# Will this change to a Trainium2 kernel pass its check?

The kernel runs 3 model parts in a row (ditxl, bertb, codegen350) on the 8 cores of one Trainium2 chip. It is written with Tile and Bass and kept as a source tree under src/, which a build step joins into one file. The check builds it, runs it in the instruction-level simulator with the race detector on, and compares the outputs with a reference. The source before the change passes.

## The change

~~~diff
--- a/src/bertb/config.py
+++ b/src/bertb/config.py
@@ -9,5 +9,5 @@
 B_V, B_O, G_A, B_A, B_DOWN, G_M, B_M, B_Q, B_K = 0, 6, 12, 18, 24, 30, 36, 42, 44
 C_GA, C_BA, C_UP, C_DOWN, ROWS = 46, 54, 62, 66, 74
 BROWS, WQKV, WO = 18, 20, 23
-WUP, WDN = (24, 25, 26, 27), (28, 30, 31, 32)
+WUP, WDN = (24, 25, 26, 27), (28, 29, 30, 32)
 
--- a/src/codegen350/config.py
+++ b/src/codegen350/config.py
@@ -5,5 +5,5 @@
 EPS = 1e-5
 PIECE = 24
 GROUP = 8
-KEYS = (34, 35, 29, 33)
+KEYS = (34, 35, 31, 33)
 
--- a/src/common/sems.py
+++ b/src/common/sems.py
@@ -1,6 +1,6 @@
 from src.common.stream import NAMES as STREAM
 DITXL = (
-    "w_q w_v b1_pe b1_dve rows_m rows_1 rows_d co_pe co_dve md_pe md_act md_dve md_h md_ha x_m1 x_m2 sd_st sd_ag sd_act ln_nm ln_ev ln_evd ln_tp qk_pe qk_act qk_dve qv_pe qv_act qt_pe qt_act qt_dve own_pe own_dve "
+    "w_q w_v b1_pe b1_dve rows_m rows_1 rows_d co_pe co_dve md_pe md_act md_dve md_h md_ha x_m1 x_m2 sd_st sd_ag sd_act ln_nm ln_ev ln_tp qk_pe qk_act qk_dve qv_pe qv_act qt_pe qt_act qt_dve own_pe own_dve "
     "x_mix0 x_mix1 op_pe op_dve op_act x_h2_00 x_h2_01 x_h2_02 x_h2_10 x_h2_11 x_h2_12 up_pe up_act dn_pe dn_dve "
     "x_ff_00 x_ff_01 x_ff_02 x_ff_10 x_ff_11 x_ff_12 rd_pe rd_dve "
     "ro_pe ro_act x_y0_0 x_y0_1"
--- a/src/ditxl/ln1.py
+++ b/src/ditxl/ln1.py
@@ -3,7 +3,7 @@
 from src.ditxl.stats import moments, rstd
 def scale(k, j):
     t, s, dve = k.t, k.s, k.dve
-    dve.wait_ge(s.sd_act, 2 * j + 2)
+    dve.wait_ge(s.sd_act, 2 * (j // 2) + 2)
     if j >= 3:
         dve.wait_ge(s.ln_tp, j - 2)
     dve.tensor_scalar(t.d_xh[:, j % 3, :], t.d_x[:, j, :], t.d_mv[:, j, 0:1], t.d_rs[:, j : j + 1], ALU.subtract, ALU.mult).then_inc(s.ln_nm, 1)
@@ -12,31 +12,31 @@
     pe.wait_ge(s.ln_nm, j + 1)
     if j >= 2:
         pe.wait_ge(s.ln_ev, j - 1)
-        pe.wait_ge(s.ln_evd, j - 1)
     slot, xh = k.bank(3 * (j % 2), 3), t.d_xh[:, j % 3, :]
     for f in range(c.KC):
         last = pe.matmul(slot[:, 128 * f : 128 * f + 128], xh[:, 128 * f : 128 * f + 128], t.ident[:], start=True, stop=True)
     last.then_inc(s.ln_tp, 1)
 def empty(k, j):
-    t, s, act, dve = k.t, k.s, k.act, k.dve
+    t, s, act = k.t, k.s, k.act
     slot = k.bank(3 * (j % 2), 3)[:, : 128 * c.KC].rearrange("p (f n) -> p f n", n=128)
     out = t.d_xT[:, :, 128 * j : 128 * j + 128]
     act.wait_ge(s.ln_tp, j + 1)
-    act.copy(out[:, 0:4, :], slot[:, 0:4, :])
-    act.copy(out[:, 8, :], slot[:, 8, :]).then_inc(s.ln_ev, 1)
-    dve.wait_ge(s.ln_tp, j + 1)
-    dve.tensor_copy(out[:, 4:8, :], slot[:, 4:8, :]).then_inc(s.ln_evd, 1)
+    act.copy(out, slot).then_inc(s.ln_ev, 1)
 def ln1(k, first, total):
-    moments(k, 0), rstd(k, 0)
-    first()
-    moments(k, 1), rstd(k, 1)
+    for j in range(4):
+        moments(k, j)
+        if j == 0:
+            first()
+    rstd(k, 0), rstd(k, 1)
+    scale(k, 0), scale(k, 1)
+    moments(k, 4), moments(k, 5)
     for j in range(c.NT):
-        scale(k, j), turn(k, j)
-        if j + 2 < c.NT:
-            moments(k, j + 2), rstd(k, j + 2)
-        if j:
-            empty(k, j - 1)
-        if j == c.NT - 2:
+        turn(k, j)
+        if j >= 2:
+            scale(k, j)
+        empty(k, j)
+        if j == 1:
+            rstd(k, 2)
+        if j == 3:
             total()
-    empty(k, c.NT - 1)
 
--- a/src/ditxl/mod.py
+++ b/src/ditxl/mod.py
@@ -65,10 +65,8 @@
     t, s, dve, act = k.t, k.s, k.dve, k.act
     dve.wait_ge(s.md_dve, 7)
     dve.wait_ge(s.ln_ev, c.NT)
-    dve.wait_ge(s.ln_evd, c.NT)
     act.wait_ge(s.md_dve, 7)
     act.wait_ge(s.ln_ev, c.NT)
-    act.wait_ge(s.ln_evd, c.NT)
     for j in range(c.KC):
         sc, sh = t.d_sc1[:, j : j + 1], t.d_sh1[:, j : j + 1]
         if j % 3 == 2:
--- a/src/ditxl/stats.py
+++ b/src/ditxl/stats.py
@@ -10,13 +10,13 @@
         dve.bn_stats(t.d_st[:, j, b, :], t.d_x[:, j, 384 * b : 384 * b + 384]).then_inc(s.sd_st, 1)
     dve.wait_ge(s.sd_st, 3 * j + 3)
     dve.bn_aggr(t.d_mv[:, j, :], t.d_st[:, j, :, :]).then_inc(s.sd_ag, 1)
-def rstd(k, j):
+def rstd(k, p):
     t, s, act = k.t, k.s, k.act
-    out = t.d_rs[:, j : j + 1]
-    if j == 0:
+    out = t.d_rs[:, 2 * p : 2 * p + 2]
+    if p == 0:
         act.wait_ge(s.su_pool, IDENT + 3)
-    act.wait_ge(s.sd_ag, j + 1)
-    act.activation(out, t.d_mv[:, j, 1:2], ACT.Ln, bias=t.eps6[:]).then_inc(s.sd_act, 1)
-    act.wait_ge(s.sd_act, 2 * j + 1)
+    act.wait_ge(s.sd_ag, 2 * p + 2)
+    act.activation(out, t.d_mv[:, 2 * p : 2 * p + 2, 1], ACT.Ln, bias=t.eps6[:]).then_inc(s.sd_act, 1)
+    act.wait_ge(s.sd_act, 2 * p + 1)
     act.activation(out, out, ACT.Exp, scale=-0.5).then_inc(s.sd_act, 1)
 
--- a/src/schedule.py
+++ b/src/schedule.py
@@ -76,6 +76,7 @@
     down.residual(k, 1)
     for p in range(3):
         down.total(k, 1, p)
+    k.pool.wait_ge(k.s.x_hand_c, exchange.RECV)
     out.rows(k, 0), out.rows(k, 1)
     rot.rotation(k, 5)
     k.pe.wait_ge(k.s.bd_act, 5)
@@ -123,11 +124,10 @@
         k.dve.memset(t.c_nm[:], 0.0).then_inc(s.end, 1)
         exchange.wait_rank0(k.sp, [s.x_y1_0], 1, s.sent1, s.own1)
         k.sp.nop().then_inc(s.got1, 1)
-    store((k.outs[1][:, :], k.y1[:, :]))
     with tc.tile_critical(name="sum", done={(s.end2, 1): used(SUM) + [k.psum[:]]}):
         cff.finish(k)
         k.sp.wait_ge(s.x_out, exchange.RECV)
         k.sp.nop().then_inc(s.end2, 1)
         k.pool.wait_ge(s.sent, 16 * exchange.SENT)
-    store((k.outs[2].rearrange("t (r f) -> t r f", r=8), t.c_y[:]))
+    store((k.outs[2].rearrange("t (r f) -> t r f", r=8), t.c_y[:]), (k.outs[1][:, :], k.y1[:, :]))
 
--- a/src/stream_order.py
+++ b/src/stream_order.py
@@ -15,13 +15,13 @@
     wait(s.at_pv, 2)
     b.up(k, 2)
     wait(s.x_h2_02, RECV)
-    b.up(k, 3), b.down(k, 0), g.keys(k, 2)
+    b.up(k, 3)
     wait(s.x_hand1, RECV)
     wait(s.op_pe, 10)
-    b.down(k, 1), b.down(k, 2)
-    wait(s.x_bmix, RECV)
+    b.down(k, 0), b.down(k, 1), b.down(k, 2), g.keys(k, 2)
     wait(s.rd_pe, 3)
     b.down(k, 3)
+    wait(s.x_bmix, RECV)
     g.keys(k, 3), g.keys(k, 0)
     wait(s.bo_pe, 3)
     g.qkv(k)
@@ -36,4 +36,5 @@
     wait(s.rd_pe, 6)
     wait(s.sent_ff, 96)
     g.values(k, 2), g.values(k, 3), g.out(k)
+    wait(s.late_v, 96)
 
~~~

## Review

The change touches weight piece slots, layer-norm 1 of ditxl, statistics, stores and the stream order. This look is to find the full stream order and which waits stand in it before the change.

~~~text
$ cat -n src/stream_order.py | sed -n '1,60p'
1	from src.bertb import load as b
2	from src.codegen350 import load as g
3	from src.common.exchange import RECV
4	from src.ditxl import load as d
5	def before_codegen(k):
6	    s, wait = k.s, k.sp.wait_ge
7	    d.first(k)
8	    d.rows(k)
9	    d.second(k)
10	    b.rows(k)
11	    b.first(k)
12	    g.rows(k)
13	    b.up(k, 0), b.up(k, 1)
14	    wait(s.x_mix0, RECV)
15	    wait(s.at_pv, 2)
16	    b.up(k, 2)
17	    wait(s.x_h2_02, RECV)
18	    b.up(k, 3), b.down(k, 0), g.keys(k, 2)
19	    wait(s.x_hand1, RECV)
20	    wait(s.op_pe, 10)
21	    b.down(k, 1), b.down(k, 2)
22	    wait(s.x_bmix, RECV)
23	    wait(s.rd_pe, 3)
24	    b.down(k, 3)
25	    g.keys(k, 3), g.keys(k, 0)
26	    wait(s.bo_pe, 3)
27	    g.qkv(k)
28	    wait(s.up_pe, 10)
29	    wait(s.dn_pe, 18)
30	    g.keys(k, 1)
31	    wait(s.bu_pe, 3)
32	    g.ff(k)
33	    wait(s.x_hand_c, RECV)
34	    wait(s.bd_pe, 2)
35	    g.values(k, 0), g.values(k, 1)
36	    wait(s.rd_pe, 6)
37	    wait(s.sent_ff, 96)
38	    g.values(k, 2), g.values(k, 3), g.out(k)
~~~

The stream order stands in src/stream_order.py lines 7 to 38, with waits on x_mix0, at_pv, x_h2_02, x_hand1, op_pe, x_bmix, rd_pe and others. This look asks in what order the engines run the parts.

~~~text
$ cat -n src/schedule.py | sed -n '1,80p'
1	from concourse import mybir
2	from src.bertb import ff, qkv as bqkv
3	from src.bertb import heads as bheads
4	from src.bertb import oproj as boproj
5	from src.bertb import out as bout
6	from src.codegen350 import ff as cff
7	from src.codegen350 import keys, rot, scores
8	from src.codegen350 import qkv as cqkv
9	from src import stream_order as stream
10	from src.codegen350.load import LATE
11	from src.plan import FIRST, LAST, SUM
12	from src.common import exchange, setup
13	from src.common.warm import warm
14	from src.ditxl import columns, down, heads, ln1, load, mod, oproj, out, own, qkv, up
15	BF, ACT = mybir.dt.bfloat16, mybir.ActivationFunctionType
16	def start(k):
17	    k.act.preload_act_table_set("exp_and_others")
18	    setup.constants(k)
19	    load.early(k)
20	    qkv.fixed(k)
21	    mod.silu(k, 7)
22	    k.act.preload_act_table_set("natural_log_exp_and_others")
23	    columns.first_biases(k, 6)
24	    ln1.ln1(k, lambda: mod.first(k, 7), lambda: mod.first_total(k, 7))
25	    mod.apply_first(k)
26	def ditxl(k):
27	    heads.run(k)
28	    mod.second_total(k, 0)
29	    oproj.send_mix(k)
30	    warm(k, 6, 6)
31	    own.own_rows(k, 2)
32	    bqkv.columns(k, 6)
33	    warm(k, 7, 5)
34	    oproj.project(k, 0), oproj.ln2_start(k, 0), oproj.ln2_end(k, 0), oproj.send_h2(k, 0)
35	    oproj.project(k, 1)
36	    up.up(k, 0, 0)
37	    oproj.ln2_start(k, 1)
38	    up.up(k, 0, 1)
39	    oproj.ln2_end(k, 1), oproj.send_h2(k, 1)
40	    k.act.preload_act_table(ACT.Gelu_apprx_tanh)
41	    up.up(k, 0, 2)
42	    down.residual(k, 0)
43	    down.down(k, 0, 0, 9)
44	    down.total(k, 0, 0), bqkv.hand_over(k, 0)
45	    up.up(k, 1, 0)
46	    down.total(k, 0, 1), bqkv.hand_over(k, 1)
47	    down.total(k, 0, 2)
48	    up.up(k, 1, 1), up.up(k, 1, 2)
49	    k.act.preload_act_table_set("natural_log_exp_and_others")
50	def bertb(k):
51	    bqkv.fixed(k)
52	    boproj.residual(k)
53	    bqkv.products(k), bqkv.empty(k)
54	    bheads.run(k)
55	    boproj.send_mix(k, 8)
56	    down.down(k, 1, 0, 5)
57	    k.pe.wait_ge(k.s.at_mix, 8)
58	    keys.turns(k, 0, (0, 4, 5))
59	    keys.turned(k, k.pe, 3)
60	    boproj.project(k)
61	    down.down(k, 1, 5, 7)
62	    boproj.ln_start(k)
63	    down.down(k, 1, 7, 9)
64	    boproj.ln_end(k)
65	    k.act.preload_act_table(ACT.Gelu_apprx_tanh)
66	    ff.up(k), ff.residual(k)
67	    k.act.preload_act_table_set("natural_log_exp_and_others")
68	    keys.turns(k, 3, (0, 6, 7))
69	    ff.down(k)
70	    rot.ranks(k), rot.masks(k)
71	    keys.turned(k, k.pe, 6)
72	    ff.ln(k)
73	    cqkv.hand_over(k)
74	    k.pe.wait_ge(k.s.bd_act, 5)
75	    warm(k, 7, 4)
76	    down.residual(k, 1)
77	    for p in range(3):
78	        down.total(k, 1, p)
79	    out.rows(k, 0), out.rows(k, 1)
80	    rot.rotation(k, 5)
~~~

This look asks how src/codegen350/load.py places and loads keys, values and the feed forward pieces.

~~~text
$ cat -n src/codegen350/load.py | sed -n '1,80p'
1	from src.common.stream import issue
2	from src.codegen350 import config as c
3	def rows(k):
4	    t, sp, g = k.t, k.sp, lambda n: k.ins["codegen350_" + n]
5	    for dst, src in ((t.c_cs[:, 0, :], g("cos")[:, :]), (t.c_cs[:, 1, :], g("sin")[:, :]), (t.c_bdn[:], g("b_down").rearrange("(a d) -> a d", a=1))):
6	        sp.dma_start(dst, src).then_inc(k.s.rows_c, 16)
7	def piece(k, name, i, tile):
8	    src = k.ins["codegen350_" + name][c.PIECE * i : c.PIECE * (i + 1)]
9	    return tile[:], src.rearrange("b h (p two) e -> (h p) b (two e)", two=2)
10	def keys(k, i):
11	    issue(k, c.KEYS[i], [piece(k, "k_past", i, (k.t.c_k0, k.t.c_k1, k.t.c_k2, k.t.c_k3)[i])])
12	LATE = {"late_q": 48, "late_f": 32, "late_v": 96}
13	def qkv(k):
14	    for i, n in enumerate("qkv"):
15	        k.sp.dma_start(k.t.c_wqkv[:, i], k.ins["codegen350_w_" + n].rearrange("(k p) n -> p k n", p=128)).then_inc(k.s.late_q, 16)
16	def ff(k):
17	    for n in ("up", "down"):
18	        dst = k.t.c_wup if n == "up" else k.t.c_wdn
19	        k.sp.dma_start(dst[:], k.ins["codegen350_w_" + n].rearrange("(k p) n -> p k n", p=128)).then_inc(k.s.late_f, 16)
20	def values(k, i):
21	    k.sp.dma_start(*piece(k, "v_past", i, (k.t.c_v0, k.t.c_v1, k.t.c_v2, k.t.c_v3)[i])).then_inc(k.s.late_v, 16)
22	def out(k):
23	    src = k.ins["codegen350_w_o"].rearrange("(h e) n -> e h n", h=2)
24	    for i in range(2):
25	        k.sp.dma_start(k.t.c_wo[64 * i : 64 * i + 64], src).then_inc(k.s.late_v, 16)
~~~

In new order b.down 3 (load 32) is issued before the wait on x_bmix; loads are 27, 28, 29, 30, 31, 32, 33, 34, 35 in issue order. Hazards: the memory of that piece against readers that x_bmix covered, ring counts, ln1 banks and d_xh order, and the pool wait before out.rows. This look asks what src/plan.py overlays on it.

~~~text
$ cat -n src/plan.py | sed -n '1,70p'
1	from concourse import mybir
2	from src.common.arena import BASE, END, run
3	from src.bertb import plan as b
4	from src.codegen350 import plan as c
5	from src.ditxl import plan as d
6	BF, F32 = mybir.dt.bfloat16, mybir.dt.float32
7	f, z = "load", "cout"
8	CONST, at = run(
9	    0,
10	    ("ident", [128, 128], BF, f, z), ("ones", [128, 128], BF, f, z), ("ident_f", [128, 128], F32, f, z), ("eps6", [128, 1], F32, f, z), ("eps5", [128, 1], F32, f, z),
11	)
12	D_COLS, at = d.columns(at)
13	B_COLS, at = b.columns(at)
14	C_CONSTS, EARLY_AT = c.consts(at)
15	EARLY, MIDDLE_AT = d.early(EARLY_AT)
16	D_FF, b_ff_at = d.ff(EARLY_AT)
17	B_FF, k0_at = b.ff(b_ff_at)
18	K0, k0_end = c.key(k0_at, 0, "oproj")
19	B_ROUND0, _ = b.over_round0(EARLY_AT)
20	C_RECEIVED, _ = c.received(EARLY_AT + 2 * 6912)
21	V01, v01_end = c.values(EARLY_AT, (0, 1))
22	V23, values_end = c.values(EARLY_AT + 3 * 6912, (2, 3), c.LAST)
23	C_VALUES = C_RECEIVED + V01 + V23
24	C_WEIGHTS, weights_end = c.weights(b_ff_at)
25	MIDDLE, ROWS_AT = d.middle(MIDDLE_AT)
26	ff_at = MIDDLE_AT + 20736
27	B_OVER_WO, over_wo_end = b.over_wo(MIDDLE_AT)
28	B_OVER_FF, k1_at = b.over_ff(ff_at)
29	K1, k1_end = c.key(k1_at, 1, "boproj")
30	ROWS, FIRST_AT = d.rows(ROWS_AT)
31	B_ACTS, acts_end = b.acts(ROWS_AT)
32	B_FIRST, k2_at = b.first(FIRST_AT)
33	C_WQKV, _ = c.wqkv(FIRST_AT)
34	C_ACTS, c_acts_end = c.acts(FIRST_AT + 13824)
35	K2, k3_at = c.key(k2_at, 2, "load")
36	K3, end = c.key(k3_at, 3, "load")
37	PLAN = CONST + D_COLS + B_COLS + C_CONSTS + EARLY + D_FF + B_FF + C_VALUES + C_WEIGHTS + MIDDLE + B_ROUND0 + B_OVER_WO + B_OVER_FF
38	PLAN += C_WQKV + ROWS + B_ACTS + B_FIRST + C_ACTS + K0 + K1 + K2 + K3
39	FREE = END - BASE - end
40	assert v01_end <= EARLY_AT + 2 * 6912 and values_end <= b_ff_at and k0_end <= MIDDLE_AT and weights_end <= k0_at and over_wo_end <= ff_at and k1_end <= ROWS_AT
41	assert c_acts_end <= k2_at and acts_end <= FIRST_AT, (c_acts_end - k2_at, acts_end - FIRST_AT)
42	assert FREE >= 0, FREE
43	BEFORE = {"c_row", "c_cs", "c_one", "c_csc", "c_swap", "c_rot"}
44	BOTH = {"c_rot4", "c_hrow", "c_first", "c_fr", "c_bdn", "c_p", "c_k0", "c_k1", "c_k2", "c_k3", "c_ya", "c_nm"}
45	SUM = {"c_part", "c_pr", "c_blk", "c_y", "ident"}
46	LAST = {n for n, *_ in C_CONSTS + C_VALUES + C_WEIGHTS + C_WQKV + C_ACTS + K0 + K1 + K2 + K3 if n not in BEFORE | SUM} | {"c_part"} | {"ident", "ones", "eps5", "b_cols", "b_y", "b_out"}
47	FIRST = {n for n, *_ in PLAN if not n.startswith("c_")} - {"b_out"} | BEFORE | BOTH
~~~

This look asks what src/ditxl/plan.py gives as sizes of the tiles and whose lifetime each has.

~~~text
$ cat -n src/ditxl/plan.py | sed -n '1,60p'
1	from concourse import mybir
2	from src.common.arena import run
3	from src.ditxl.config import D, E, KC, L, M1, M2, NT, ROWS, T
4	BF, F32 = mybir.dt.bfloat16, mybir.dt.float32
5	def columns(at):
6	    col = [128, KC]
7	    return run(
8	        at,
9	        ("d_rows", [ROWS, 128], BF, "load", "ln1"), ("d_cols", [128, ROWS], F32, "ln1", "nout"), ("d_bm", [128, M2], F32, "ln1", "attn"),
10	        ("d_rows1", [M1, 128], BF, "load", "ln1"), ("d_b1", [128, M1], F32, "ln1", "ln1"), ("d_cond", [2, 128], BF, "load", "ln1"), ("d_cc", [128, 2], F32, "ln1", "ln1"),
11	        ("d_th", [128, 2], F32, "ln1", "ln1"), ("d_half", [128, 2], F32, "ln1", "ln1"), ("d_silu", [128, 2], BF, "ln1", "attn"),
12	        ("d_m1", [128, M1], F32, "ln1", "ln1"), ("d_m1r", [M1, 128], F32, "ln1", "ln1"),
13	        ("d_sh1", col, F32, "ln1", "qkv"), ("d_sc1", col, F32, "ln1", "qkv"),
14	        ("d_m2", [128, M2], F32, "qkv", "attn"), ("d_m2r", [M2, 128], F32, "qkv", "attn"),
15	        ("d_mod", [128, 4, KC], F32, "attn", "nout"), ("d_mbo", col, F32, "attn", "oproj"), ("d_mbd", col, F32, "attn", "nout"),
16	        ("d_st", [128, NT, 3, 6], F32, "ln1", "ln1"), ("d_mv", [128, NT, 2], F32, "ln1", "ln1"), ("d_rs", [128, NT], F32, "ln1", "ln1"),
17	        ("d_nmax", [128, 2 * NT], BF, "attn", "attn"), ("d_rec", [128, NT, 1], F32, "attn", "attn"),
18	    )
19	def early(at):
20	    x, at = run(at, ("d_x", [128, NT, D], BF, "load", "ln1"), ("d_xh", [128, 3, D], BF, "ln1", "ln1"))
21	    p, _ = run(x[0][3], ("d_pT", [128, 2, NT, T], BF, "attn", "attn"))
22	    qk, _ = run(x[0][3], ("d_qk", [128, NT, 288], BF, "qkv", "qkv"))
23	    xt, at = run(at, ("d_xT", [128, KC, T], BF, "ln1", "ln1"), ("d_wm1", [128, 128 * M1], BF, "load", "ln1"), ("d_wm1b", [16, 128 * M1], BF, "load", "ln1"))
24	    w, _ = run(xt[0][3], ("d_wm2", [128, 128 * M2], BF, "qkv", "attn"), ("d_wm2b", [16, 128 * M2], BF, "qkv", "attn"))
25	    rest, at = run(
26	        at,
27	        ("d_hT", [128, KC, T], BF, "ln1", "qkv"), ("d_wqkv", [128, 3, KC, 144], BF, "load", "qkv"),
28	        *((f"d_{n}T{h}", [128, T], BF, "load", "attn") for n in "qk" for h in range(2)), ("d_vA", [128, NT, 2, E + 1], BF, "load", "attn"),
29	    )
30	    return x + p + qk + xt + w + rest, at
31	def middle(at):
32	    return run(at, ("d_wo", [128, KC, D], BF, "load", "oproj"), ("d_wup", [128, KC, 576], BF, "load", "battn"), ("d_wdn", [128, 5, D], BF, "load", "nout"))
33	def rows(at):
34	    ch, f = [128, 2, KC, L], "oproj"
35	    first, mid = run(
36	        at,
37	        ("d_mix", [128, NT, 144], BF, "attn", "attn"), ("d_mr", [L, 2, 8, 144], BF, "load", f), ("d_xo", [2 * L, D], BF, "load", f),
38	        ("d_xb", ch, F32, "attn", f), ("d_mT", ch, BF, f, f), ("d_rb", ch, BF, f, f), ("d_c", ch, BF, f, f),
39	        ("d_sq", ch, BF, f, f), ("d_rstd", [128, 2, L], F32, f, f), ("d_t", ch, BF, f, f),
40	    )
41	    blocks, _ = run(mid, ("d_m1a", [M1, 8, 128], F32, "load", "ln1"), ("d_m2a", [M2, 8, 128], F32, "load", "attn"))
42	    last, end = run(
43	        mid,
44	        ("d_h2", ch, BF, f, "upn"), ("d_out", [L, 2, D], BF, "upn", "nout"), ("d_r", ch, F32, f, "nout"), ("d_y", ch, BF, "dnc", "boproj"),
45	    )
46	    return first + blocks + last, end
47	def ff(at):
48	    every, got = [128, 8, KC, L], ("oproj", "nout")
49	    return run(
50	        at,
51	        ("d_h2a0", every, BF, "oproj", "upn"), ("d_pr0", every, BF, "oproj", "upn"), ("d_h2a1", every, BF, "oproj", "battn"),
52	        ("d_hid", [128, 5, 384], BF, "upc", "dnn"), ("d_part", every, BF, "dnc", "nout"), ("d_pr1", every, BF, *got),
53	    )
~~~

This look asks how issue in src/common/stream.py picks a queue semaphore for each load number and what it waits for first.

~~~text
$ cat -n src/common/stream.py | sed -n '1,50p'
1	RING = 8
2	NAMES = [f"stream{i}" for i in range(RING)]
3	def issue(k, first, loads):
4	    for i, (dst, src) in enumerate(loads, first):
5	        if i >= RING:
6	            k.sp.wait_ge(k.ring[i % RING], 16 * (i // RING))
7	        k.sp.dma_start(dst, src).then_inc(k.ring[i % RING], 16)
8	def issue_by_rank(k, first, count, loads_of):
9	    for i in range(first, first + count):
10	        if i >= RING:
11	            k.sp.wait_ge(k.ring[i % RING], 16 * (i // RING))
12	    for arm in k.sp.switch_core_id(n=128):
13	        for i, (dst, src) in enumerate(loads_of(arm.logical % 8), first):
14	            k.sp.dma_start(dst, src).then_inc(k.ring[i % RING], 16)
~~~

This look asks what the whole of src/ditxl/ln1.py orders between turn, empty and scale before the change.

~~~text
$ cat -n src/ditxl/ln1.py | sed -n '1,45p'
1	from src.common.kernel import ALU, BF
2	from src.ditxl import config as c
3	from src.ditxl.stats import moments, rstd
4	def scale(k, j):
5	    t, s, dve = k.t, k.s, k.dve
6	    dve.wait_ge(s.sd_act, 2 * j + 2)
7	    if j >= 3:
8	        dve.wait_ge(s.ln_tp, j - 2)
9	    dve.tensor_scalar(t.d_xh[:, j % 3, :], t.d_x[:, j, :], t.d_mv[:, j, 0:1], t.d_rs[:, j : j + 1], ALU.subtract, ALU.mult).then_inc(s.ln_nm, 1)
10	def turn(k, j):
11	    t, s, pe = k.t, k.s, k.pe
12	    pe.wait_ge(s.ln_nm, j + 1)
13	    if j >= 2:
14	        pe.wait_ge(s.ln_ev, j - 1)
15	        pe.wait_ge(s.ln_evd, j - 1)
16	    slot, xh = k.bank(3 * (j % 2), 3), t.d_xh[:, j % 3, :]
17	    for f in range(c.KC):
18	        last = pe.matmul(slot[:, 128 * f : 128 * f + 128], xh[:, 128 * f : 128 * f + 128], t.ident[:], start=True, stop=True)
19	    last.then_inc(s.ln_tp, 1)
20	def empty(k, j):
21	    t, s, act, dve = k.t, k.s, k.act, k.dve
22	    slot = k.bank(3 * (j % 2), 3)[:, : 128 * c.KC].rearrange("p (f n) -> p f n", n=128)
23	    out = t.d_xT[:, :, 128 * j : 128 * j + 128]
24	    act.wait_ge(s.ln_tp, j + 1)
25	    act.copy(out[:, 0:4, :], slot[:, 0:4, :])
26	    act.copy(out[:, 8, :], slot[:, 8, :]).then_inc(s.ln_ev, 1)
27	    dve.wait_ge(s.ln_tp, j + 1)
28	    dve.tensor_copy(out[:, 4:8, :], slot[:, 4:8, :]).then_inc(s.ln_evd, 1)
29	def ln1(k, first, total):
30	    moments(k, 0), rstd(k, 0)
31	    first()
32	    moments(k, 1), rstd(k, 1)
33	    for j in range(c.NT):
34	        scale(k, j), turn(k, j)
35	        if j + 2 < c.NT:
36	            moments(k, j + 2), rstd(k, j + 2)
37	        if j:
38	            empty(k, j - 1)
39	        if j == c.NT - 2:
40	            total()
41	    empty(k, c.NT - 1)
~~~

src/ditxl/ln1.py shows that d_xh row reuse waits on ln_tp j-2 and a bank set is reused after ln_ev j-1. This look asks by which numbers src/codegen350/keys.py waits for the key loads.

~~~text
$ cat -n src/codegen350/keys.py | sed -n '1,34p'
1	from src.common.kernel import BF
2	from src.common.stream import RING
3	from src.codegen350 import config as c
4	GROUPS = c.B // c.GROUP
5	def tile(k, b):
6	    t = k.t
7	    return (t.c_k0, t.c_k1, t.c_k2, t.c_k3)[b // c.PIECE], b % c.PIECE
8	def key_t(k, b):
9	    v, i = tile(k, b)
10	    return v[:, i, :]
11	ORDER = (6, 7, 8, 9, 10, 11, 0, 1, 2, 3, 4, 5)
12	def turn(k, r, bank):
13	    s, pe, engine = k.s, k.pe, (k.act, k.dve)[r % 2]
14	    first = c.GROUP * ORDER[r]
15	    v, i = tile(k, first)
16	    if i == 0:
17	        n = c.KEYS[first // c.PIECE]
18	        pe.wait_ge(k.ring[n % RING], 16 * (n // RING + 1))
19	    ps = k.bank(bank, dt=BF)
20	    for b in range(c.GROUP):
21	        last = pe.transpose(ps[:, 128 * b : 128 * b + 128], v[:, i + b, :], k.t.ident[:])
22	    last.then_inc(s.ck_pe, 1)
23	    engine.wait_ge(s.ck_pe, r + 1)
24	    out, src = v[:, i : i + c.GROUP, :], ps.rearrange("p (b n) -> p b n", n=128)
25	    if engine is k.act:
26	        engine.copy(out, src).then_inc(s.ck_act, 1)
27	    else:
28	        engine.tensor_copy(out, src).then_inc(s.ck_dve, 1)
29	def turns(k, first, banks):
30	    for i, bank in enumerate(banks):
31	        turn(k, first + i, bank)
32	def turned(k, engine, n):
33	    engine.wait_ge(k.s.ck_act, (n + 1) // 2)
34	    engine.wait_ge(k.s.ck_dve, n // 2)
~~~

This look asks where src/bertb/plan.py places b_wdn3 and the other pieces and with what lifetimes.

~~~text
$ cat -n src/bertb/plan.py | sed -n '1,34p'
1	from concourse import mybir
2	from src.common.arena import run
3	from src.bertb.config import D, E, FF, HC, KC, L, NT, ROWS, T
4	BF, F32 = mybir.dt.bfloat16, mybir.dt.float32
5	def columns(at):
6	    return run(at, ("b_rows", [ROWS, 128], BF, "load", "qkv"), ("b_cols", [128, ROWS], F32, "qkv", "cout"), ("b_up", [HC, 128], BF, "load", "bup"))
7	UP, DN = [128, KC, 768], [128, 6, D]
8	def first(at):
9	    return run(
10	        at,
11	        ("b_wqkv", [128, 3, KC, 128], BF, "load", "bqkv"), ("b_wo", [128, KC, D], BF, "load", "boproj"), ("b_pT", [128, 2, NT, T], BF, "battn", "battn"),
12	        ("b_wup0", UP, BF, "load", "bup"), ("b_wup1", UP, BF, "load", "bup"),
13	    )
14	def ff(at):
15	    return run(at, ("b_wup2", UP, BF, "oproj", "bup"), ("b_wup3", UP, BF, "oproj", "bup"), ("b_wdn0", DN, BF, "oproj", "bdn"))
16	def over_round0(at):
17	    return run(at, ("b_wdn3", DN, BF, "bqkv", "bdn"))
18	def over_wo(at):
19	    return run(at, ("b_wdn1", DN, BF, "upc", "bdn"), ("b_wdn2", DN, BF, "upc", "bdn"), ("b_out", [L, D], BF, "bout", "bout"))
20	def over_ff(at):
21	    return run(at, ("b_hid", [128, HC, L], BF, "bup", "bdn"), ("b_x1b", [128, KC, L], F32, "boproj", "bdn"))
22	def acts(at):
23	    ch = [128, KC, L]
24	    return run(
25	        at,
26	        ("b_xa", [128, 8, KC, L], BF, "upc", "bqkv"),
27	        *((f"b_{n}{h}", [128, T], BF, "upc", "battn") for n in ("qT", "kT") for h in range(2)),
28	        ("b_vT", [128, T], BF, "bqkv", "bqkv"), ("b_vA", [128, NT, 2, E + 1], BF, "upc", "battn"),
29	        ("b_nmax", [128, 2 * NT], BF, "battn", "battn"), ("b_rec", [128, NT, 1], F32, "battn", "battn"),
30	        ("b_mix", [128, NT, 128], BF, "battn", "battn"), ("b_mr", [L, 8, 128], BF, "upc", "boproj"), ("b_mT", ch, BF, "boproj", "boproj"),
31	        ("b_xb", ch, F32, "bqkv", "boproj"), ("b_r", ch, F32, "boproj", "bdn"), ("b_rb", ch, BF, "boproj", "bdn"), ("b_c", ch, BF, "boproj", "bdn"),
32	        ("b_sq", ch, BF, "boproj", "bdn"), ("b_rstd", [128, L], F32, "boproj", "bdn"), ("b_t", ch, BF, "boproj", "bdn"),
33	        ("b_x1", ch, BF, "boproj", "bdn"), ("b_y", ch, BF, "bdn", "bout"),
34	    )
~~~

This look asks what src/bertb/ff.py waits for before it reads the down pieces.

~~~text
$ cat -n src/bertb/ff.py | sed -n '1,57p'
1	from src.common.kernel import ACT, ALU
2	from src.common.norm_t import Norm, norm
3	from src.common.stream import RING
4	from src.bertb import config as c
5	UP, DOWN, STATS = (1, 2, 3), (4, 5), (6, 7)
6	PER = c.HC // 3
7	def up(k):
8	    t, s, pe, act = k.t, k.s, k.pe, k.act
9	    pe.wait_ge(s.rows_u, 16)
10	    pe.wait_ge(s.dn_dve, 18)
11	    at = lambda q, i: k.bank(UP[q])[:, c.L * i : c.L * i + c.L]
12	    for q in range(3):
13	        for i in range(PER):
14	            m = PER * q + i
15	            pe.matmul(at(q, i), t.b_up[:], t.ident[: c.HC, m : m + 1].to_broadcast([c.HC, c.L]), start=i == 0, stop=False, skip_group_check=True)
16	    for q in range(3):
17	        for i in range(PER):
18	            m = PER * q + i
19	            if m % 6 == 0:
20	                n = c.WUP[m // 6]
21	                w = (t.b_wup0, t.b_wup1, t.b_wup2, t.b_wup3)[m // 6]
22	                pe.wait_ge(k.ring[n % RING], 16 * (n // RING + 1))
23	            for j in range(c.KC):
24	                if m == 0:
25	                    pe.wait_ge(s.bo_dve, 7 + j)
26	                last = pe.matmul(at(q, i), w[:, j, 128 * (m % 6) : 128 * (m % 6) + 128], t.b_x1[:, j, :], start=False, stop=j == c.KC - 1, skip_group_check=True)
27	        last.then_inc(s.bu_pe, 1)
28	        act.wait_ge(s.bu_pe, q + 1)
29	        act.activation(t.b_hid[:, PER * q : PER * q + PER, :], k.bank(UP[q])[:, : PER * c.L].rearrange("p (m l) -> p m l", l=c.L), ACT.Gelu_apprx_tanh).then_inc(s.bu_act, 1)
30	def residual(k):
31	    t, s, dve = k.t, k.s, k.dve
32	    dve.wait_ge(s.bo_dve, 12)
33	    dve.tensor_tensor(t.b_x1b[:], t.b_x1[:], t.b_cols[:, c.B_DOWN : c.B_DOWN + 6].unsqueeze(2).to_broadcast([128, c.KC, c.L]), ALU.add).then_inc(s.bd_dve, 1)
34	def down(k):
35	    t, s, pe, dve = k.t, k.s, k.pe, k.dve
36	    for q in range(3):
37	        pe.wait_ge(s.bu_act, q + 1)
38	        for n in ((0, 1), (2,), (3,))[q]:
39	            n = c.WDN[n]
40	            pe.wait_ge(k.ring[n % RING], 16 * (n // RING + 1))
41	        for f in range(c.KC):
42	            out = k.bank(DOWN[f // 3])[:, c.L * (f % 3) : c.L * (f % 3) + c.L]
43	            for j in range(PER * q, PER * q + PER):
44	                w = (t.b_wdn0, t.b_wdn1, t.b_wdn2, t.b_wdn3)[j // 6]
45	                last = pe.matmul(out, w[:, j % 6, 128 * f : 128 * f + 128], t.b_hid[:, j, :], start=j == 0 and f % 3 == 0, stop=j == c.HC - 1, skip_group_check=True)
46	            if q == 2 and f % 3 == 2:
47	                last.then_inc(s.bd_pe, 1)
48	    dve.wait_ge(s.bd_dve, 1)
49	    for g in range(2):
50	        dve.wait_ge(s.bd_pe, g + 1)
51	        f = slice(3 * g, 3 * g + 3)
52	        out = k.bank(DOWN[g])[:, : 3 * c.L].rearrange("p (f l) -> p f l", l=c.L)
53	        dve.tensor_tensor(t.b_r[:, f, :], out, t.b_x1b[:, f, :], ALU.add).then_inc(s.bd_dve, 1)
54	def ln(k):
55	    t, s = k.t, k.s
56	    m = Norm(t.b_r[:], t.b_rb[:], t.b_c[:], t.b_sq[:], t.b_rstd[:], t.b_t[:], t.eps5[:], c.D, STATS, (s.bd_pe, s.bd_dve, s.bd_act), {"pe": 2, "dve": 1, "act": 0})
57	    norm(k, m, 2, t.b_y[:], t.b_cols[:, c.G_M : c.G_M + 6], t.b_cols[:, c.B_M : c.B_M + 6])
~~~

This look asks what src/ditxl/down.py counts with rd_pe and dn_pe, and where it receives the down parts.

~~~text
$ cat -n src/ditxl/down.py | sed -n '1,50p'
1	from src.common import exchange
2	from src.common.kernel import ALU
3	from src.common.stream import RING
4	from src.ditxl import config as c
5	BANKS = ((0, 4, 5), (1, 2, 3))
6	SUM_BANKS = ((0, 4, 5), (1, 2, 3))
7	def down(k, u, first, last_chunk):
8	    t, s, pe, dve = k.t, k.s, k.pe, k.dve
9	    if first == 0:
10	        if u == 0:
11	            for i in (c.WDN, c.WDN + 1):
12	                pe.wait_ge(k.ring[i % RING], 16 * (i // RING + 1))
13	            pe.wait_ge(s.op_act, 12)
14	        else:
15	            pe.wait_ge(s.up_act, 10)
16	            dve.wait_ge(s.sent_ff, 3 * exchange.SENT)
17	    for m in range(first, last_chunk):
18	        if m >= 3:
19	            pe.wait_ge(s.dn_dve, 9 * u + m - 2)
20	        ps = k.bank(BANKS[u][m % 3])[:, :384]
21	        for j, n in enumerate(c.CHUNKS):
22	            if m == 0:
23	                pe.wait_ge(s.up_act, 5 * u + j + 1)
24	            mm = pe.matmul(ps, t.d_wdn[:n, j, 128 * m : 128 * m + 128], t.d_hid[:n, j, :], start=j == 0, stop=j == 4)
25	        mm.then_inc(s.dn_pe, 1)
26	        dve.wait_ge(s.dn_pe, 9 * u + m + 1)
27	        dve.tensor_copy(t.d_part[:, :, m, :], ps.rearrange("p (s l) -> p s l", s=8)).then_inc(s.dn_dve, 1)
28	        if m % 3 == 2:
29	            p = m // 3
30	            k.pool.wait_ge(s.dn_dve, 9 * u + m + 1)
31	            f = slice(m - 2, m + 1)
32	            exchange.scatter(k, (t.d_pr0, t.d_pr1)[u][:, :, f, :], t.d_part[:, :, f, :], getattr(s, f"x_ff_{u}{p}"), "R p S m l -> S p R m l", s.sent_ff)
33	def residual(k, u):
34	    t, dve = k.t, k.dve
35	    dve.tensor_tensor(t.d_r[:, u], t.d_r[:, u], t.d_mbd[:].unsqueeze(2).to_broadcast([128, c.KC, c.L]), ALU.add).then_inc(k.s.rd_dve, 1)
36	def total(k, u, p):
37	    t, s, pe, dve = k.t, k.s, k.pe, k.dve
38	    ps = k.bank(SUM_BANKS[u][p])[:, : 3 * c.L]
39	    f = slice(3 * p, 3 * p + 3)
40	    pe.wait_ge(getattr(s, f"x_ff_{u}{p}"), exchange.RECV)
41	    pe.wait_ge(s.dn_dve, 9 * u + 7 + p)
42	    for r in range(8):
43	        mm = pe.matmul(ps, t.ident[:], (t.d_pr0, t.d_pr1)[u][:, r, f, :], start=r == 0, stop=r == 7)
44	    mm.then_inc(s.rd_pe, 1)
45	    dve.wait_ge(s.rd_pe, 3 * u + p + 1)
46	    if p == 0:
47	        dve.wait_ge(s.rd_dve, 10 * u + 1)
48	    for m in range(3):
49	        j = 3 * p + m
50	        dve.scalar_tensor_tensor(t.d_y[:, u, j, :], ps[:, c.L * m : c.L * m + c.L], t.d_mod[:, 3, j : j + 1], t.d_r[:, u, j, :], ALU.mult, ALU.add).then_inc(s.rd_dve, 1)
~~~

keys.py line 17 derives the ring wait from c.KEYS, ff.py lines 20 and 39 from WUP and WDN. b_wdn3 lies at EARLY_AT, over d_h2a0 and d_pr0; its overwrite keeps the wait on rd_pe 3. This look asks which banks src/ditxl/qkv.py uses after ln1, and what waits stand ahead of them.

~~~text
$ cat -n src/ditxl/qkv.py | sed -n '1,66p'
1	from src.common.kernel import ACT, ALU
2	from src.common.stream import RING
3	from src.ditxl import config as c
4	TILE_BANK = (6, 7, 0, 1, 2, 3)
5	V_BANK = (4, 5)
6	TURN_BANK = ((6, 0), (2, 6))
7	def fixed(k):
8	    t, s, pool = k.t, k.s, k.pool
9	    todo = [(t.d_vA[:, :, :, c.E : c.E + 1], 1.0)] + [(v[64:128, :], 0.0) for v in (t.d_qT0, t.d_kT0, t.d_qT1, t.d_kT1)]
10	    todo += [(v[c.AUG : c.AUG + 1, :], 1.0) for v in (t.d_kT0, t.d_kT1)]
11	    pool.wait_ge(s.su_pool, 9)
12	    for i, (out, value) in enumerate(todo):
13	        pool.wait_ge(s.su_fix, i)
14	        pool.memset(out, value).then_inc(s.su_fix, 1)
15	FIXED = 7
16	def tokens(k):
17	    t, s, pe = k.t, k.s, k.pe
18	    pe.wait_ge(s.w_q, 16)
19	    pe.wait_ge(k.ring[c.WK % RING], 16 * (c.WK // RING + 1))
20	    for j in range(c.KC):
21	        pe.wait_ge((s.md_h, s.md_h, s.md_ha)[j % 3], (2 * (j // 3) + 1, 2 * (j // 3) + 2, j // 3 + 1)[j % 3])
22	        for n in range(c.NT):
23	            last = pe.matmul(k.bank(TILE_BANK[n])[:, :288], t.d_hT[:, j, 128 * n : 128 * n + 128], t.d_wqkv[:, 0:2, j, :], start=j == 0, stop=j == c.KC - 1)
24	            if j == c.KC - 1:
25	                last.then_inc(s.qk_pe, 1)
26	    for n in range(c.NT):
27	        engine, done = ((k.act, s.qk_act), (k.dve, s.qk_dve))[n % 2]
28	        engine.wait_ge(s.qk_pe, n + 1)
29	        src = k.bank(TILE_BANK[n])[:, :288]
30	        (engine.copy(t.d_qk[:, n, :], src) if engine is k.act else engine.tensor_copy(t.d_qk[:, n, :], src)).then_inc(done, 1)
31	def v(k, u):
32	    t, s, pe, act = k.t, k.s, k.pe, k.act
33	    if u == 0:
34	        pe.wait_ge(s.w_v, 16)
35	    ps = k.bank(V_BANK[u])
36	    for i in range(3):
37	        for j in range(c.KC):
38	            n = 128 * (3 * u + i)
39	            last = pe.matmul(ps[:, 144 * i : 144 * i + 144], t.d_hT[:, j, n : n + 128], t.d_wqkv[:, 2, j, :], start=j == 0, stop=j == c.KC - 1)
40	    last.then_inc(s.qv_pe, 1)
41	    act.wait_ge(s.qv_pe, u + 1)
42	    act.copy(t.d_vA[:, 3 * u : 3 * u + 3, :, : c.E], ps[:, :432].rearrange("p (i h e) -> p i h e", i=3, h=2)).then_inc(s.qv_act, 1)
43	def turn(k, h):
44	    t, s, pe = k.t, k.s, k.pe
45	    pe.wait_ge(s.qk_act, 3)
46	    pe.wait_ge(s.qk_dve, 3)
47	    for i in range(2):
48	        if (h, i) == (1, 1):
49	            pe.wait_ge(s.qt_act, 1)
50	        ps = k.bank(TURN_BANK[h][i], 2)
51	        for n in range(c.NT):
52	            at = 144 * i + c.E * h
53	            last = pe.matmul(ps[: c.E, 128 * n : 128 * n + 128], t.d_qk[:, n, at : at + c.E], t.ident[:], start=True, stop=True)
54	        last.then_inc(s.qt_pe, 1)
55	def empty_turn(k, engine, i, h):
56	    t, s = k.t, k.s
57	    out = ((t.d_qT0, t.d_qT1), (t.d_kT0, t.d_kT1))[i][h][: c.E, :]
58	    at = (c.B_Q, c.B_K)[i] + h
59	    ps, bias = k.bank(TURN_BANK[h][i], 2)[: c.E, : c.T], t.d_cols[: c.E, at : at + 1]
60	    engine.wait_ge(s.co_dve, 1)
61	    engine.wait_ge(s.su_fix, FIXED)
62	    engine.wait_ge(s.qt_pe, 2 * h + i + 1)
63	    if engine is k.act:
64	        engine.activation(out, ps, ACT.Identity, bias=bias).then_inc(s.qt_act, 1)
65	    else:
66	        engine.tensor_scalar(out, ps, bias, None, ALU.add).then_inc(s.qt_dve, 1)
~~~

tokens waits on md_h and md_ha per block, and apply_first waits on ln_ev 6, so banks 0 to 5 are free; the empty_turn read of two banks shows reads may span banks. This step is to find out whether the hazards weighed on the read lines leave the changed kernel passing.

## Verdict

1. The change pairs the ditxl statistics, gives the whole emptying to ACT, renumbers loads 29 to 31, issues b_wdn3 before the x_bmix wait, adds two waits and moves the y1 store.
2. Counts: rstd p waits sd_ag 2p+2 and adds two to sd_act; scale j waits 2(j//2)+2. Two moments stand ahead of each rstd, and rstd 2 stands before scale 4 is needed, so no cycle appears.
3. PSUM: turn j needs ln_ev j-1, now signalled after the complete copy. d_xh rows still need ln_tp j-2. apply_first waits ln_ev 6, and tokens waits md_h, before banks 0 to 3 are reused. Reads over several banks are allowed; empty_turn does one.
4. Loads: the issue order gives 27, 28, 29, 30, 31, 32, 33, 34, 35, matching WDN and KEYS; ff.py and keys.py derive their waits from these.
5. Memory: b_wdn3 takes 9216 bytes at EARLY_AT, over d_h2a0 (6912) and the start of d_pr0. The kept rd_pe 3 follows up(0,*) and total(0,2) on PE. This was the heaviest risk, and it is closed. b_wdn0, b_wdn1, b_wdn2 and c_k2 are not issued earlier past a guard.
6. The pool wait on x_hand_c stands after hand_over on every core; late_v reaches 4*16+2*16=96. Neither blocks.
7. The bodies of heads stay unread, weighed as small.

Forecast: passes.

## The check

~~~text
tile_stack_ditxl_bertb_codegen350.py: 43 modules, 1775 lines
Relative error of output 0 in the simulator: 2.491e-03
Relative error of output 1 in the simulator: 5.698e-03
Relative error of output 2 in the simulator: 7.306e-03
1 passed
~~~

## What the pass rests on

The check passed, with relative errors of 2.491e-03, 5.698e-03 and 7.306e-03. The lines read leave the wait on rd_pe 3 ahead of b_wdn3 as the heaviest guard, since x_bmix now stands behind it. Is that wait what orders the load with the reads of d_pr0?

In src/stream_order.py the wait on rd_pe 3 keeps the load of b_wdn3 behind down.total(k, 0, 2), a reader of d_pr0. Both tiles share bytes 6912 to 9215 from EARLY_AT. The changed order issues this load ahead of the x_bmix wait, so x_bmix no longer covers it; x_hand1 likely covers just the total of part 1, which precedes the hand-over. Without rd_pe 3 the DMA write and the PE read of d_pr0 are unordered, a data race.

~~~diff
--- a/src/stream_order.py
+++ b/src/stream_order.py
@@ -19,7 +19,6 @@
     wait(s.x_hand1, RECV)
     wait(s.op_pe, 10)
     b.down(k, 0), b.down(k, 1), b.down(k, 2), g.keys(k, 2)
-    wait(s.rd_pe, 3)
     b.down(k, 3)
     wait(s.x_bmix, RECV)
     g.keys(k, 3), g.keys(k, 0)
~~~

The race detector likely stops the run with a RaceCondition between the SP load into b_wdn3 and the PE matmuls of down.total that read d_pr0, or the remote write of x_ff_02 into d_pr0.

~~~text
tile_stack_ditxl_bertb_codegen350.py: 43 modules, 1774 lines
E   concourse.bass_interp.WorkerRaceCondition: Worker process crashed during simulation: 1 (exit code 1), 2 (exit code 1), 3 (exit code 1), 4 (exit code 1), 5 (exit code 1), 6 (exit code 1), 7 (exit code 1), 8 (exit code 1)
E   Worker 1 raised bass_rust.RaceCondition: Single-core race (core 0)
E   WRITE(timed_kernel/b_wdn3_173) without proper synchronization with prior op READ(timed_kernel/d_pr0_154) which is PE instruction #812, but this WRITE is only synchronized with PE instructions through #811. The current op is SDMA packets on HWDGE queue of SP (qSPDynamicHW) engines 0,1,2,3,4,5,6,7,8,9,10,11,12,13,14,15 (#55 on engine 0).
E   Prior Instruction I-2881 :  PE Matmult wait:S[dn_dve]>=9 out=[dt.float32@banks_set+2560:[[4096, 128], [1, 144]]] in=[dt.bfloat16@timed_kernel/d_pr0_154_set+288:[[3456, 128], [1, 144]], dt.bfloat16@timed_kernel/ident_94_set:[[128, 128], [1, 128]]] start_tensor_calc=True stop_tensor_calc=False tile_size=(128, 128) tile_position=(0, 0)  layer=timed_kernel
E   Current Instruction I-1492 :  SP DMACopy wait:S[stream0]>=64 out=[dt.bfloat16@timed_kernel/b_wdn3_173_set:[[4608, 128], [768, 6], [1, 768]]] in=[dt.bfloat16@bertb_w_down_set+1769472:[[768, 128], [98304, 6], [1, 768]]] queue=qSPDynamicHW mode=Copy oob_is_err=True cce_op=AluOpType.bypass single_packet=False ant_dge_precooked=True  update:S[stream0]+=16 layer=timed_kernel
E   Prior READ AP: PhysicalAccessPattern(ap=[[3456, 128], [1, 144]], offset=288, dtype=dt.bfloat16, dynamic_ap_info=None, memref='timed_kernel/d_pr0_154', memsetref='timed_kernel/d_pr0_154_set', shape_register=None, bass_ap=None)
E   Current WRITE AP: PhysicalAccessPattern(ap=[[4608, 128], [768, 6], [1, 768]], offset=0, dtype=dt.bfloat16, dynamic_ap_info=None, memref='timed_kernel/b_wdn3_173', memsetref='timed_kernel/b_wdn3_173_set', shape_register=None, bass_ap=None)
E   Shadow view of prior READ:1343
E   Shadow view of current WRITE:1627
E   Prior Instruction Traceback:
E     File "test_sim_stack_ditxl_bertb_codegen350.py", line 1161, in test_tile_stack_ditxl_bertb_codegen350
E       _rtest()
E     File "test_sim_stack_ditxl_bertb_codegen350.py", line 867, in test_tile_stack_ditxl_bertb_codegen350
E       _ret = tile_stack_ditxl_bertb_codegen350_kernel(tc, ins, outs)
E     File "src/main.py:27, in tile_stack_ditxl_bertb_codegen350_kernel
E       schedule__program(k)
E     File "src/schedule.py:115, in schedule__program
E       schedule__ditxl(k)
E     File "src/schedule.py:47, in schedule__ditxl
E       ditxl_down__total(k, 0, 2)
E     File "src/ditxl/down.py:43, in ditxl_down__total
E       mm = pe.matmul(ps, t.ident[:], (t.d_pr0, t.d_pr1)[u][:, r, f, :], start=r == 0, stop=r == 7)
E   Current Instruction Traceback:
E     File "test_sim_stack_ditxl_bertb_codegen350.py", line 1161, in test_tile_stack_ditxl_bertb_codegen350
E       _rtest()
E     File "test_sim_stack_ditxl_bertb_codegen350.py", line 867, in test_tile_stack_ditxl_bertb_codegen350
E       _ret = tile_stack_ditxl_bertb_codegen350_kernel(tc, ins, outs)
E     File "src/main.py:27, in tile_stack_ditxl_bertb_codegen350_kernel
E       schedule__program(k)
E     File "src/schedule.py:113, in schedule__program
E       stream_order__before_codegen(k)
E     File "src/stream_order.py:22, in stream_order__before_codegen
E       bertb_load__down(k, 3)
E     File "src/bertb/load.py:30, in bertb_load__down
E       common_stream__issue(k, bertb_config__WDN[i], [bertb_load__cut(k, i)[1]])
E     File "src/common/stream.py:7, in common_stream__issue
E       k.sp.dma_start(dst, src).then_inc(k.ring[i % common_stream__RING], 16)
E   caused by RuntimeError: in instruction I-1492: OpDebugInfo(OpDebugInfoData { op_name: None, tensorizer_id: None, filename: Some("tile_stack_ditxl_bertb_codegen350.py"), lineno: Some(38), bass_funcname: Some("common_stream__issue"), kernel_name: Some("test_tile_stack_ditxl_bertb_codegen350:timed_kernel"), 
E   (The other workers' errors are in this exception's `raised`, and on stderr.)
1 failed
~~~

## Why

The changed kernel passed. In src/stream_order.py it issues b.down(k, 3), the load of b_wdn3, ahead of the wait on x_bmix, but still behind the wait on rd_pe 3. src/plan.py places b_wdn3 at EARLY_AT, where its 9216 bytes cover d_h2a0 and the first 2304 bytes of d_pr0. The third increment of rd_pe follows the matmuls of down.total(k, 0, 2), which read d_pr0. With that wait removed from the changed kernel, the race detector reported a RaceCondition between the load's write and such a matmul's read. The runs do not isolate the new ln1 order, the renumbered loads, the two added waits or the moved y1 store. In these runs, the load of b_wdn3 over d_pr0 held with the wait on rd_pe 3 ahead of it, and raced in the changed order without that wait.

Read before the verdict: src/stream_order.py:1-60, src/schedule.py:1-80, src/codegen350/load.py:1-80, src/plan.py:1-70, src/ditxl/plan.py:1-60, src/common/stream.py:1-50, src/ditxl/ln1.py:1-45, src/codegen350/keys.py:1-34, src/bertb/plan.py:1-34, src/bertb/ff.py:1-57, src/ditxl/down.py:1-50, src/ditxl/qkv.py:1-66.
